# Will this change to a Trainium2 kernel pass its check?

The kernel runs 4 model parts in a row (deberta, fastc, griffin, zamba) on the 8 cores of one Trainium2 chip. It is written with Tile and Bass and kept as a source tree under src/, which a build step joins into one file. The check builds it, runs it in the instruction-level simulator with the race detector on, and compares the outputs with a reference. The source before the change passes.

## The change

~~~diff
--- a/src/common/exchange.py
+++ b/src/common/exchange.py
@@ -15,6 +15,11 @@
 def receive(k, ticket, hold=False):
     sem, n, dst = ticket
     k.cc.wait_inc(sem, n, acquire=[dst], block_collective=hold)
+def signal(k, release):
+    sem = next_sem(k)
+    return sem, k.cc.remote_sem_update_broadcast(sem, release=[t[:] for t in release]).ins.remote_sem_inc()
+def hold(k, ticket):
+    k.cc.wait_inc(*ticket, block_collective=True)
 def gather(k, dst, src, pattern, **sizes):
     receive(k, send(k, dst, src, pattern, **sizes))
 def scatter(k, dst, src, pattern):
--- a/src/common/heads.py
+++ b/src/common/heads.py
@@ -45,6 +45,7 @@
         for c in range(B):
             mm = nc.tensor.matmul(out, lhsT=pt[h % 2][:, c, :], rhs=values[:, c, h * E : h * E + E], start=c == 0, stop=c == B - 1)
         mm.then_inc(k.mixed, 1)
+    nc.scalar.preload_act_table(ACT.Exp)
     score(0)
     score(1)
     maximum(0)
--- a/src/common/mlp.py
+++ b/src/common/mlp.py
@@ -1,6 +1,7 @@
 def up(k, n, b, blocks, chunks, weights, xT, hid, func, bias, T):
     p, a, v, g = n
     nc = k.nc
+    nc.scalar.preload_act_table(func)
     nc.tensor.wait_ge(k.dve, v)
     nc.tensor.wait_ge(k.act, a)
     for h in range(blocks):
--- a/src/deberta/ffn.py
+++ b/src/deberta/ffn.py
@@ -1,5 +1,6 @@
 from concourse import mybir
 from src.common import mlp, norm
+from src.common.vectors import turn_rows
 from src.fastc import load as f_load
 from src.deberta.config import C, D, DOWN, EPS, FF, FIRST, HALVES, T, UP, WO
 ACT = mybir.ActivationFunctionType
@@ -31,6 +32,8 @@
         return ws.view(FIRST + DOWN + h // C, C, D)[:, h % C, :]
     mlp.up(k, n, 0, BLOCKS, C, w_up, k["x1T"], k["hidT"], ACT.Gelu_apprx_tanh, k["cols0"][:, 30:54], T)
     n = f_load.keep_small(k, n)
+    k.nc.tensor.wait_ge(k.got[1], 96 + 16 * 23)
+    n = turn_rows(k, n, k["vrows2"], k["cols2"], 7)
     begin = lambda out, f: norm.begin_turned(k, out, k["x1T"][:, f.start // 128 : f.stop // 128, :], k["row_bdown"][:, f])
     n = mlp.down(k, n, 0, BLOCKS, w_down, k["hidT"], begin, 4, HALVES, T)
     n = norm.stats(k, n, [k.bank(4 + i)[0:T, 0:w] for i, (_, w) in enumerate(HALVES)], n[0] - 1)
--- a/src/fastc/conv.py
+++ b/src/fastc/conv.py
@@ -7,6 +7,7 @@
 def gated(k, n, ws):
     p, a, v, g = n
     nc, w, at = k.nc, ws.view(FIRST + PW1, C, 1024), COLS["b_pw1"]
+    nc.scalar.preload_act_table(ACT.Sigmoid)
     nc.tensor.wait_ge(k.dve, v)
     nc.tensor.wait_ge(k.act, a)
     for j in range(C):
@@ -33,6 +34,7 @@
 def convolve(k, n, ws):
     p, a, v, g = n
     nc, ps = k.nc, k.bank(0)[0:OWN, :]
+    nc.scalar.preload_act_table(ACT.Silu)
     nc.tensor.wait_ge(k.dve, v)
     for c in range(C):
         for j in range(TAPS):
--- a/src/fastc/plan.py
+++ b/src/fastc/plan.py
@@ -31,7 +31,7 @@
     ("f_pt1", (128, BLOCKS, T), BF),
     ("y1", (128, D), BF),
 ]
-PREPARED = "vrows1 fropein frope4 cols1 rope rot"
+PREPARED = "vrows1 vrows2 fropein frope4 cols1 cols2 rope rot"
 FIRST_PART = "y0 fx fnorm fhT fhid fraw ft1 ft2 f_qT f_diag f_rows cols1 rope rot"
 ATTENTION = "fx f_qT fmix fmixT wide_g wide_b f_p0 f_p1 f_pt0 f_pt1 f_keys f_values f_rows cols1"
 REST = "fx ftmp fnorm fhT fhid fu fu2 fsig wide_g wide_b y1 f_diag f_rows edge cols1"
@@ -55,10 +55,10 @@
         ws.load(FIRST + i, parts[i], done)
     nc.sync.wait_ge(k.pe, n[0])
     ws.load(FIRST + 3, parts[3], done, 16)
-    for j in range(4):
+    for j in range(2):
         nc.sync.wait_ge(k.upped, 6 * j + 6)
         ws.load(FIRST + 4 + j, parts[4 + j], done, 16)
-    nc.sync.wait_ge(k.pe, n[0] + 5)
-    for j in range(4):
-        ws.load(FIRST + 8 + j, parts[8 + j], done, 16)
+def load_rest(k, ws, done):
+    for i, part in enumerate(loads(k.ins)[6:]):
+        ws.load(FIRST + 6 + i, part, done)
 
--- a/src/griffin/gates.py
+++ b/src/griffin/gates.py
@@ -10,6 +10,7 @@
 def gates(k, n, ws):
     p, a, v, g = n
     nc = k.nc
+    nc.scalar.preload_act_table_set("exp_and_others")
     for j, (at, width) in enumerate(((2 * KC * A, 2 * B), (0, A), (KC * A, A))):
         w = part(ws, WRI, at, KC, width)
         for c in range(KC):
@@ -37,6 +38,7 @@
         nc.vector.wait_ge(k.act, at + 3)
         ti = view("ti", tile)
         nc.vector.scalar_tensor_tensor(out=ti, in0=ti, scalar=1.0, in1=view("uc", tile), op0=ALU.add, op1=ALU.mult).then_inc(k.dve, 1)
+    nc.scalar.preload_act_table(ACT.Sqrt)
     for i, tile in enumerate((1, 0)):
         nc.scalar.wait_ge(k.dve, v + 3 * i + 2)
         nc.scalar.activation(out=view("root", tile), in_=view("root", tile), func=ACT.Sqrt).then_inc(k.act, 1)
--- a/src/griffin/inproj.py
+++ b/src/griffin/inproj.py
@@ -41,6 +41,5 @@
     ps_y = project(k, ya, 2, A)
     nc.scalar.wait_ge(k.pe, p + 5)
     nc.scalar.activation(out=k["g_sidea"][:], in_=ps_y, func=ACT.Gelu_apprx_tanh, bias=column(k, "b_y", 0)).then_inc(k.act, 1)
-    nc.scalar.activation(out=k["g_c"][0:1, 9:10], in_=k["half"][0:1, 0:1], func=ACT.Exp).then_inc(k.act, 1)
-    return p + 5, a + 4, v + 3, g + 2
+    return p + 5, a + 3, v + 3, g + 2
 
--- a/src/griffin/mlp.py
+++ b/src/griffin/mlp.py
@@ -3,21 +3,24 @@
 from src.griffin.plan import gate, part, up
 ALU = mybir.AluOpType
 ACT = mybir.ActivationFunctionType
+def row_scales(k, n):
+    p, a, v, g = n
+    nc, rs = k.nc, k["g_rs"][:]
+    nc.tensor.matmul(k.bank(7), lhsT=k["ones32"][0:8, :], rhs=k["g_ss8"][:], start=True, stop=True).then_inc(k.pe, 1)
+    nc.scalar.wait_ge(k.pe, p + 1)
+    nc.scalar.activation(out=rs, in_=k.bank(7), func=ACT.Ln, scale=1.0 / D, bias=k["g_c"][:, 8:9]).then_inc(k.act, 1)
+    nc.scalar.wait_ge(k.act, a + 1)
+    nc.scalar.activation(out=rs, in_=rs, func=ACT.Exp, scale=-0.5).then_inc(k.act, 1)
+    nc.vector.wait_ge(k.act, a + 2)
+    return p + 1, a + 2, v, g
 def hidden(k, n, m, ws, done):
     p, a, v, g = n
     nc, at, rs = k.nc, 2 * m, k["g_rs"][:]
+    nc.scalar.preload_act_table(ACT.Gelu_apprx_tanh)
     for j, w in enumerate((gate, up)):
         for c in range(8):
             mm = nc.tensor.matmul(k.bank(at + j), lhsT=w(ws, c)[:, m * 128 : m * 128 + 128], rhs=k["g_x2"][:, c, :], start=c == 0, stop=c == 7)
         mm.then_inc(k.pe, 1)
-    if m == 0:
-        nc.tensor.matmul(k.bank(7), lhsT=k["ones32"][0:8, :], rhs=k["g_ss8"][:], start=True, stop=True).then_inc(k.pe, 1)
-        nc.scalar.wait_ge(k.pe, p + 3)
-        nc.scalar.activation(out=rs, in_=k.bank(7), func=ACT.Ln, scale=1.0 / D, bias=k["g_c"][:, 8:9]).then_inc(k.act, 1)
-        nc.scalar.wait_ge(k.act, a + 1)
-        nc.scalar.activation(out=rs, in_=rs, func=ACT.Exp, scale=-0.5).then_inc(k.act, 1)
-        a += 2
-        nc.vector.wait_ge(k.act, a)
     nc.vector.wait_ge(k.pe, p + 1)
     nc.vector.tensor_tensor(out=k["g_gate"][:], in0=k.bank(at), in1=rs, op=ALU.mult).then_inc(k.dve, 1)
     nc.scalar.wait_ge(k.dve, v + 1)
@@ -28,7 +31,7 @@
     nc.vector.wait_ge(k.pe, p + 2)
     nc.vector.tensor_tensor(out=k[f"g_hid{m}own"][:], in0=k["g_gate"][:], in1=k.bank(at + 1), op=ALU.mult).then_inc(k.dve, 1)
     done[(k.dve, v + 3)] = [k[f"g_hid{m}own"][:]]
-    return p + (3 if m == 0 else 2), a + 1, v + 3, g
+    return p + 2, a + 1, v + 3, g
 def down(k, n, ws, done):
     p, a, v, g = n
     nc, w, ps = k.nc, part(ws, UD, 4 * FF, 24, 128), k.bank(6)
@@ -48,6 +51,6 @@
     nc.scalar.wait_ge(k.pe, p + 2)
     nc.scalar.copy(out=k["y2rows"][:], in_=rows.rearrange("p (j f) -> p j f", f=128)).then_inc(k.act, 1)
     done[(k.act, a + 1)] = [k["y2rows"][:]]
-    nc.scalar.activation(out=k["g_c"][0:1, 9:10], in_=k["ones32"][0:1, 0:1], func=ACT.Ln).then_inc(k.act, 1)
-    return p + 2, a + 2, v + 2, g
+    nc.scalar.preload_act_table_set("natural_log_exp_and_others")
+    return p + 2, a + 1, v + 2, g
 
--- a/src/griffin/outproj.py
+++ b/src/griffin/outproj.py
@@ -23,7 +23,7 @@
     nc.scalar.wait_ge(k.pe, p + 2)
     nc.scalar.copy(out=k["g_ssrow"][:], in_=row).then_inc(k.act, 1)
     done[(k.act, a + 2)] = [k["g_ssrow"][:]]
-    nc.scalar.activation(out=k["g_c"][0:1, 9:10], in_=k["ones32"][0:1, 0:1], func=ACT.Ln).then_inc(k.act, 1)
+    nc.scalar.preload_act_table_set("natural_log_exp_and_others")
     done[(k.dve, v + 1)] = [k["g_x2b"][:]]
-    return p + 2, a + 3, v + 2, g
+    return p + 2, a + 2, v + 2, g
 
--- a/src/schedule.py
+++ b/src/schedule.py
@@ -2,10 +2,10 @@
 from src.common import exchange
 from src.common.arena import BF, Kit
 from src.common.consts import build_consts, place_consts
-from src.common.exchange import gather, receive, scatter, send
+from src.common.exchange import gather, hold, receive, scatter, send, signal
 from src.common.section import close, section
 from src.common.stream import Stream
-from src.common.vectors import load_rows, turn_rows
+from src.common.vectors import load_rows
 from src.deberta import attention as d_attention
 from src.deberta import ffn as d_ffn
 from src.deberta import load as d_load
@@ -45,8 +45,7 @@
         k.t[f"y{i}all"] = k.nc.dram_tensor(f"y{i}all", list(outs[i].shape), BF)
     stack.enter_context(tc.manual_schedule())
     with exchange.open_exchange(k, [k[n] for n in (*LANDING, "y0all", "y1all", "y2all")]):
-        y0 = deberta(k, ws)
-        fastc(k, ws, y0)
+        fastc(k, ws, deberta(k, ws))
         y2 = griffin(k, ws)
         zamba(k, ws, y2)
 def deberta(k, ws):
@@ -72,11 +71,13 @@
         nc.sync.wait_ge(k.scored, 1)
         for j in range(1, 4):
             d_load.load_bias(k, j)
-        for i in range(3, 12):
+        for i in range(3, 8):
             ws.load(i, loads[i], done)
-        load_rows(k, k["vrows2"], g_load.rows(k) + z_load.rows(k), k.got[3])
+        load_rows(k, k["vrows2"], g_load.rows(k) + z_load.rows(k), k.got[1])
         z_load.load_small(k, k.got[3])
-        done[(k.got[3], 16 * 27)] = [k["vrows2"][:], k["z_wdt"][:], k["z_heads"][:]]
+        done[(k.got[3], 16 * 4)] = [k["z_wdt"][:], k["z_heads"][:]]
+        for i in range(8, 12):
+            ws.load(i, loads[i], done)
         n = d_attention.attend(k, (0, 0, 0, 0))
         n = d_ffn.project(k, n, ws)
         f_plan.load_behind_deberta(k, ws, done, n)
@@ -84,31 +85,33 @@
         n = f_load.turn_small(k, n)
         n = d_ffn.ffn(k, n, ws)
         close(k, done, n, d_plan.MAIN + " " + f_plan.PREPARED + " ident rev ones half cols0 stat banks0 banks1 banks2 banks3")
-    return send(k, k["y0all"][:, :], k["y0"][4:100, :], "R p f -> S (R p) f")
-def fastc(k, ws, y0):
+    return signal(k, [k[name] for name in "pos0 pos1 pos2 pos3 row_bo row_bdown row_gm row_bm".split()])
+def fastc(k, ws, past_deberta):
+    nc = k.nc
     with section(k, "f_first") as done:
-        nc, loads = k.nc, g_plan.loads(k.ins)
         n = f_ffn.first_norm(k, (0, 0, 0, 0))
         n = f_ffn.half_step(k, n, 24, ws, "f1", F1UP, F1DOWN, k["y0"])
         n = f_load.diagonals(k, n)
-        for i in range(2):
-            nc.sync.wait_ge(k.upped, 32 + 8 * i)
-            ws.load(24 + i, loads[i], done)
-        nc.sync.wait_ge(k.pe, n[0])
-        ws.load(26, loads[2], done)
-        ws.load(27, loads[3], done)
+        n = z_load.constants(k, n)
+        n = g_load.diagonals(k, n)
+        n = g_load.constants(k, n)
         n = f_ffn.normed(k, n, 6, True, "a")
         n = f_qkv.qkv(k, n, ws, done)
-        n = turn_rows(k, n, k["vrows2"], k["cols2"], 7)
-        n = g_load.constants(k, n)
-        close(k, done, n, f_plan.FIRST_PART + " vrows2 cols2 g_c ident twice ones half stat w5 banks0 banks1 banks2 banks3")
-    receive(k, y0, hold=True)
-    gather(k, k["f_keys"][:], k["f_keys_own"][:].rearrange("p m t -> p (m t)"), "R p f -> S p R f")
-    gather(k, k["f_values"][:], k["f_values_own"][0:96, :], "R (c i) f -> S (R i) c f", c=6)
+        names = " cols2 g_c g_diaga g_diagb z_heads z_headf z_eps z_skip z_tri z_diag ident twice ones half stat w0 w1 w2 w3 w4 w5"
+        close(k, done, n, f_plan.FIRST_PART + names + " banks0 banks1 banks2 banks3")
+    hold(k, past_deberta)
+    keys = send(k, k["f_keys"][:], k["f_keys_own"][:].rearrange("p m t -> p (m t)"), "R p f -> S p R f")
+    values = send(k, k["f_values"][:], k["f_values_own"][0:96, :], "R (c i) f -> S (R i) c f", c=6)
+    receive(k, keys)
+    receive(k, values, hold=True)
+    gather(k, k["y0all"][:, :], k["y0"][4:100, :], "R p f -> S (R p) f")
     z_loads = z_plan.loads(k)
     with section(k, "f_attention") as done:
         n = f_attention.attend(k, (0, 0, 0, 0), ws)
         nc.sync.wait_ge(k.scored, 13)
+        f_plan.load_rest(k, ws, done)
+        for i, parts in enumerate(g_plan.loads(k.ins)):
+            ws.load(24 + i, parts, done)
         ws.load(28, z_loads[0], done)
         nc.sync.wait_ge(k.pe, n[0])
         ws.load(29, z_loads[1], done)
@@ -125,20 +128,23 @@
         ws.load(31, z_loads[3], done)
         n = f_ffn.normed(k, n, 1, False, "f2")
         n = f_ffn.half_step(k, n, 40, ws, "f2", F2UP, F2DOWN, k["fx"])
+        for i in range(2):
+            nc.sync.wait_ge(k.upped, 48 + 8 * i)
+            ws.load(32 + i, z_loads[4 + i], done)
         n = g_load.fold_in(k, n, ws)
-        n = g_load.diagonals(k, n)
         n = g_load.fold_mlp(k, n, ws)
         n = f_finish.finish(k, n)
         n = g_handover.prepare(k, n, done)
-        names = " g_diaga g_diagb cols2 ident twice ones half stat w0 w2 w3 w8 w9 w10 w11 banks0 banks1 banks2 banks3"
+        names = " cols2 ident twice ones half stat w0 w2 w3 w10 w11 banks0 banks1 banks2 banks3"
         close(k, done, n, f_plan.REST + names)
     gather(k, k["g_h"][:], k["g_hs"][:], "R p c t -> S p R c t")
     scatter(k, k["g_x1"][:], k["g_xs"][:], "R p S t -> S p R t")
 def griffin(k, ws):
     with section(k, "g_in") as done:
-        n = g_inproj.branches(k, (0, 0, 0, 0), ws, done)
-        n = z_fold.fold_in(k, n, ws, (*z_fold.PG, *z_fold.U[0:2]))
-        close(k, done, n, "g_h g_upa g_upb g_diaga g_diagb g_sidea g_sideb cols2 g_c half w0 w4 w5 w6 banks0 banks1 banks2")
+        n = z_fold.fold_in(k, (0, 0, 0, 0), ws, z_fold.U)
+        n = g_inproj.branches(k, n, ws, done)
+        n = z_fold.fold_in(k, n, ws, (*z_fold.PG, *z_fold.DT))
+        close(k, done, n, "g_h g_upa g_upb g_diaga g_diagb g_sidea g_sideb cols2 w0 w4 w5 w6 z_wdt banks0 banks1 banks2")
     gather(k, k["g_ub"][:], k["g_ucb"][0:32, :], "R (b i) t -> S (R i) b t", b=2)
     receive(k, send(k, k["g_ua"][:], k["g_uca"][:], "R p t -> S p R t"), hold=True)
     gather(k, k["y1all"][:, :], k["y1"][4:100, :], "R p f -> S (R p) f")
@@ -147,34 +153,28 @@
         n = g_gates.gates(k, (0, 0, 0, 0), ws)
         k.nc.sync.wait_ge(k.pe, 1)
         z_loads = z_plan.loads(k)
-        for i in (32, 33):
-            ws.load(i, z_loads[i - 28], done)
+        ws.load(34, z_loads[6], done)
         n = g_gates.recur(k, n, done)
-        n = z_load.constants(k, n)
-        n = z_fold.fold_in(k, n, ws, z_fold.U[2:])
+        n = z_fold.fold_in(k, n, ws, z_fold.Z)
         names = " ".join(f"g_{x}{t}" for x in ("u", "uc", "keep", "ti", "root", "trail", "side") for t in "ab")
-        close(k, done, n, names + " w1 g_c z_heads z_headf z_eps z_skip z_tri z_diag ident cols2 w5 w6 banks0 banks1")
+        close(k, done, n, names + " w1 g_c cols2 w7 w8 banks0 banks1")
     gather(k, k["g_sb"][:], k["g_gsb"][0:32, :], "R (b i) t -> S (R i) b t", b=2)
     gather(k, k["g_sa"][:], k["g_gsa"][:], "R p t -> S p R t")
     with section(k, "g_out") as done:
         n = g_outproj.project(k, (0, 0, 0, 0), ws, done)
-        close(k, done, n, "g_sa g_sb g_x1 g_x2T g_sq g_c cols2 ones ones32 w0 banks3")
+        close(k, done, n, "g_sa g_sb g_x1 g_x2T g_sq cols2 ones w0 banks3")
     gather(k, k["g_x2"][:], k["g_x2b"][:], "R p t -> S p R t")
     gather(k, k["g_ss8"][:], k["g_ssrow"][:], "R p t -> S (R p) t")
     for m in range(3):
         with section(k, f"g_hidden{m}") as done:
-            n = g_mlp.hidden(k, (0, 0, 0, 0), m, ws, done)
-            if m == 0:
-                k.nc.sync.wait_ge(k.pe, 1)
-                ws.load(34, z_loads[6], done)
-            more = (" g_ss8 ones32 g_c banks3", "", " z_wdt w7 w8 cols2")[m]
-            if m == 2:
-                n = z_fold.fold_in(k, n, ws, (*z_fold.Z, *z_fold.DT))
+            n = g_mlp.row_scales(k, (0, 0, 0, 0)) if m == 0 else (0, 0, 0, 0)
+            n = g_mlp.hidden(k, n, m, ws, done)
+            more = " g_ss8 ones32 g_c banks3" if m == 0 else ""
             close(k, done, n, f"g_x2 g_rs g_gate g_gel w2 w3 banks{m}" + more)
         gather(k, k[f"g_hid{m}"][:], k[f"g_hid{m}own"][:], "R p t -> S p R t")
     with section(k, "g_down") as done:
         n = g_mlp.down(k, (0, 0, 0, 0), ws, done)
-        close(k, done, n, "g_hid0 g_hid1 g_hid2 g_x2T y2T g_c ones32 ident w3 banks2 banks3")
+        close(k, done, n, "g_hid0 g_hid1 g_hid2 g_x2T y2T ident w3 banks2 banks3")
     receive(k, send(k, k["z_x"][:], k["y2T"][:, 0:256], "R p t -> S p R t"), hold=True)
     return send(k, k["y2all"][:, :], k["y2rows"][:], "R p j f -> S (j p) (R f)")
 def zamba(k, ws, y2):
--- a/src/zamba/inproj.py
+++ b/src/zamba/inproj.py
@@ -85,9 +85,11 @@
     into_conv(k, 3, val1, p + 5)
     nc.vector.wait_ge(k.act, a + 8)
     time_steps(k, v + 4, p + 6)
+    nc.scalar.preload_act_table(ACT.Softplus)
     nc.scalar.wait_ge(k.dve, v + 6)
     nc.scalar.activation(out=s[:, 8:16], in_=s[:, 8:16], func=ACT.Softplus).then_inc(k.act, 1)
     nc.tensor.wait_ge(k.pool, g + 1)
+    nc.scalar.preload_act_table(ACT.Silu)
     for i, name in enumerate(("z_put", "z_get")):
         ps = convolve_keys(k, i, v + 1 + i)
         nc.scalar.wait_ge(k.pe, p + 7 + i)
--- a/src/zamba/plan.py
+++ b/src/zamba/plan.py
@@ -5,8 +5,9 @@
     k.place_all(LAST + 5248 + 2048, [("z_wdt", (128, 16, H), BF), ("z_heads", (128, 3, H), BF)])
     k.place_all(GB, [("z_x", (128, 8, N), BF), ("y3all", (128, 8, 2, OWN), BF)])
     k.place_all(GA, [("z_v0", (128, 8, 2, N), BF), ("z_v1", (128, 8, 2, N), BF), ("z_ss", (128, 8, 2), F32)])
-    k.place("z_diag", (128, TAPS * TILES, 128), BF, GA + 17920)
-    k.place_all(WORK + 28736, [("z_tri", (128, 2, N), F32), ("z_skip", (128, H, E), BF), ("z_headf", (128, 3, H), F32), ("z_eps", (128, 2), F32)])
+    k.place("z_diag", (128, TAPS * TILES, 128), BF, GA + 18432)
+    k.place("z_tri", (128, 2, N), F32, WORK + 31744)
+    k.place_all(WORK + 37952, [("z_skip", (128, H, E), BF), ("z_headf", (128, 3, H), F32), ("z_eps", (128, 2), F32)])
     end = k.place_all(WORK, OWN_TENSORS)
     assert end <= WORK + 28736, end - WORK
     k.place("z_m", (128, H, 384), BF, WORK)
--- a/src/zamba/ssd.py
+++ b/src/zamba/ssd.py
@@ -40,6 +40,7 @@
     def gated(h):
         nc.vector.wait_ge(k.pe, p + OUT[h])
         nc.vector.tensor_tensor(out=own(h), in0=k.bank(6 + h % 2)[:, 0:N], in1=k["z_gate"][:, h, :], op=ALU.mult).then_inc(k.dve, 1)
+    nc.scalar.preload_act_table(ACT.Exp)
     nc.vector.wait_ge(k.dve, v)
     nc.tensor.wait_ge(k.dve, v)
     nc.tensor.wait_ge(k.act, a)
~~~

## Review

The diff moves the vrows2 load from semaphore got[3] to got[1], reorders weight loads around it in deberta of src/schedule.py, and adds a wait of 96 + 16 * 23 on got[1] in src/deberta/ffn.py. From the old deberta and fastc sections: which loads increment got[3], and in what order do the loads and the turns stand?

~~~text
$ cat -n src/schedule.py | sed -n '24,103p'
24	from src.griffin import inproj as g_inproj
25	from src.griffin import load as g_load
26	from src.griffin import mlp as g_mlp
27	from src.griffin import outproj as g_outproj
28	from src.griffin import plan as g_plan
29	from src.zamba import fold as z_fold
30	from src.zamba import inproj as z_inproj
31	from src.zamba import load as z_load
32	from src.zamba import outproj as z_outproj
33	from src.zamba import plan as z_plan
34	from src.zamba import ssd as z_ssd
35	LANDING = ("keys", "values", "f_keys", "f_values", "g_h", "g_x1", "g_ua", "g_ub", "g_sa", "g_sb", "g_x2", "g_ss8", "g_hid0", "g_hid1", "g_hid2", "z_x", "z_v0", "z_v1", "z_ss", "y3all")
36	def run(tc, ins, outs, stack):
37	    k = Kit(tc, ins, outs, stack)
38	    place_consts(k)
39	    ws = Stream(k)
40	    d_plan.place(k)
41	    f_plan.place(k)
42	    g_plan.place(k)
43	    z_plan.place(k)
44	    for i in range(3):
45	        k.t[f"y{i}all"] = k.nc.dram_tensor(f"y{i}all", list(outs[i].shape), BF)
46	    stack.enter_context(tc.manual_schedule())
47	    with exchange.open_exchange(k, [k[n] for n in (*LANDING, "y0all", "y1all", "y2all")]):
48	        y0 = deberta(k, ws)
49	        fastc(k, ws, y0)
50	        y2 = griffin(k, ws)
51	        zamba(k, ws, y2)
52	def deberta(k, ws):
53	    nc, loads = k.nc, d_plan.loads(k.ins)
54	    with section(k, "d_keys") as done:
55	        ws.load(0, loads[0], done)
56	        ws.load(1, loads[1], done)
57	        k.pid_act, k.pid_sp = nc.scalar.partition_id(), nc.sync.partition_id()
58	        d_load.load_rows(k, done)
59	        d_load.load_bias(k, 0)
60	        done[(k.got[4], 48)] = [k["pos0"][:]]
61	        ws.load(2, loads[2], done)
62	        n = build_consts(k)
63	        n = d_qkv.turn_x(k, n)
64	        n = d_qkv.keys(k, n, ws, done)
65	        n = d_qkv.queries(k, n, ws)
66	        n = d_qkv.values(k, n, ws, done)
67	        f_load.load_small(k, done)
68	        close(k, done, n, "ident twice rev ones ones32 half cols0 stat x16 xT qT vrows vrows2 w0 w1 w2 banks0 banks1 banks2 banks3")
69	    gather(k, k["keys"][:], k["keys_own"][:].rearrange("p m t -> p (m t)"), "R p f -> S p R f")
70	    gather(k, k["values"][:], k["values_own"][0:96, :], "R (c i) f -> S (R i) c f", c=6)
71	    with section(k, "d_main") as done:
72	        nc.sync.wait_ge(k.scored, 1)
73	        for j in range(1, 4):
74	            d_load.load_bias(k, j)
75	        for i in range(3, 12):
76	            ws.load(i, loads[i], done)
77	        load_rows(k, k["vrows2"], g_load.rows(k) + z_load.rows(k), k.got[3])
78	        z_load.load_small(k, k.got[3])
79	        done[(k.got[3], 16 * 27)] = [k["vrows2"][:], k["z_wdt"][:], k["z_heads"][:]]
80	        n = d_attention.attend(k, (0, 0, 0, 0))
81	        n = d_ffn.project(k, n, ws)
82	        f_plan.load_behind_deberta(k, ws, done, n)
83	        n = d_ffn.normed(k, n)
84	        n = f_load.turn_small(k, n)
85	        n = d_ffn.ffn(k, n, ws)
86	        close(k, done, n, d_plan.MAIN + " " + f_plan.PREPARED + " ident rev ones half cols0 stat banks0 banks1 banks2 banks3")
87	    return send(k, k["y0all"][:, :], k["y0"][4:100, :], "R p f -> S (R p) f")
88	def fastc(k, ws, y0):
89	    with section(k, "f_first") as done:
90	        nc, loads = k.nc, g_plan.loads(k.ins)
91	        n = f_ffn.first_norm(k, (0, 0, 0, 0))
92	        n = f_ffn.half_step(k, n, 24, ws, "f1", F1UP, F1DOWN, k["y0"])
93	        n = f_load.diagonals(k, n)
94	        for i in range(2):
95	            nc.sync.wait_ge(k.upped, 32 + 8 * i)
96	            ws.load(24 + i, loads[i], done)
97	        nc.sync.wait_ge(k.pe, n[0])
98	        ws.load(26, loads[2], done)
99	        ws.load(27, loads[3], done)
100	        n = f_ffn.normed(k, n, 6, True, "a")
101	        n = f_qkv.qkv(k, n, ws, done)
102	        n = turn_rows(k, n, k["vrows2"], k["cols2"], 7)
103	        n = g_load.constants(k, n)
~~~

Those lines show vrows2 loaded at line 77 on got[3], with 27 increments expected with z_load, and turned at line 102 in f_first; the got[1] writers were not shown. From the new got[1] wait in the diff: which lines use each got semaphore, vrows1, vrows2, keep_small, load_rows and turn_rows?

~~~text
$ grep -rnE 'k\.got|got\b.*=|vrows|def (load_rows|turn_rows|load_small|turn_small|keep_small|load_bias)|preload_act|def (section|close)|keep_small' src
src/deberta/plan.py:6:    k.place_all(LAST, [("stat", (128, 64), F32), ("y0", (128, D), BF), ("vrows", (128, 128), BF), ("vrows1", (128, 128), BF), ("vrows2", (128, 128), BF)])
src/deberta/attention.py:15:            k.nc.vector.wait_ge(k.got[4 + h // 3], 48)
src/deberta/ffn.py:33:    n = f_load.keep_small(k, n)
src/deberta/load.py:8:def load_rows(k, done):
src/deberta/load.py:11:        nc.scalar.dma_start(out=k["x16"][row : row + n, :], in_=x[bass.ds(first, n), :]).then_inc(k.got[0], 16)
src/deberta/load.py:14:        nc.scalar.dma_start(out=k["vrows"][at : at + src.shape[0], :], in_=src).then_inc(k.got[1], 16)
src/deberta/load.py:16:        nc.scalar.dma_start(out=k[name][:], in_=k.ins["deberta_" + src].rearrange("(o f) -> o f", o=1)).then_inc(k.got[3], 16)
src/deberta/load.py:17:    done[(k.got[3], 16 * len(ROWS))] = [k[name][:] for name, _ in ROWS]
src/deberta/load.py:18:def load_bias(k, j):
src/deberta/load.py:23:        nc.sync.dma_start(out=k[f"pos{j}"][T - row - n : T - row, :, :], in_=src).then_inc(k.got[4 + j], 16)
src/deberta/qkv.py:10:    nc.tensor.wait_ge(k.got[0], 48)
src/deberta/qkv.py:16:    nc.tensor.wait_ge(k.got[1], 96)
src/deberta/qkv.py:17:    nc.tensor.transpose(cols, k["vrows"][0:VECTORS, :], k["ident"][0:VECTORS, 0:VECTORS]).then_inc(k.pe, 1)
src/schedule.py:60:        done[(k.got[4], 48)] = [k["pos0"][:]]
src/schedule.py:68:        close(k, done, n, "ident twice rev ones ones32 half cols0 stat x16 xT qT vrows vrows2 w0 w1 w2 banks0 banks1 banks2 banks3")
src/schedule.py:77:        load_rows(k, k["vrows2"], g_load.rows(k) + z_load.rows(k), k.got[3])
src/schedule.py:78:        z_load.load_small(k, k.got[3])
src/schedule.py:79:        done[(k.got[3], 16 * 27)] = [k["vrows2"][:], k["z_wdt"][:], k["z_heads"][:]]
src/schedule.py:102:        n = turn_rows(k, n, k["vrows2"], k["cols2"], 7)
src/schedule.py:104:        close(k, done, n, f_plan.FIRST_PART + " vrows2 cols2 g_c ident twice ones half stat w5 banks0 banks1 banks2 banks3")
src/common/section.py:3:def section(k, name):
src/common/section.py:7:def close(k, done, n, names):
src/common/arena.py:24:        self.got = [tc.alloc_semaphore(f"got{i}") for i in range(8)]
src/common/consts.py:27:    nc.vector.memset(k["vrows2"][:], 0.0).then_inc(k.dve, 1)
src/common/vectors.py:3:def load_rows(k, tile, plan, sem):
src/common/vectors.py:7:def turn_rows(k, n, tile, cols, bank):
src/fastc/plan.py:34:PREPARED = "vrows1 fropein frope4 cols1 rope rot"
src/fastc/load.py:9:def load_small(k, done):
src/fastc/load.py:12:    load = lambda out, src: nc.scalar.dma_start(out=out, in_=src).then_inc(k.got[2], 16)
src/fastc/load.py:16:        load(k["vrows1"][at : at + src.shape[0], :], src)
src/fastc/load.py:26:    done[(k.got[2], SMALL)] = [k[name][:] for name in ("vrows1", "f_rows", "edge", "fropein")]
src/fastc/load.py:27:def turn_small(k, n):
src/fastc/load.py:33:    nc.tensor.transpose(ps[:, 0:128], k["vrows1"][:], k["ident"][:])
src/fastc/load.py:39:def keep_small(k, n):
src/zamba/load.py:16:def load_small(k, sem):
~~~

The got[1] writer is src/deberta/load.py:14, waited for in src/deberta/qkv.py:16 with 96, and another old got[3] writer is src/deberta/load.py:16. From section and close in that list: does closing a section clear semaphores such as got, which decides whether 96 still stands in got[1] during d_main?

~~~text
$ cat -n src/common/section.py | sed -n '1,60p'
1	from contextlib import contextmanager
2	@contextmanager
3	def section(k, name):
4	    done = {}
5	    with k.tc.tile_critical(name=name, done=done):
6	        yield done
7	def close(k, done, n, names):
8	    tensors = [k[name] for name in names.split()]
9	    for sem, count in zip((k.pe, k.act, k.dve, k.pool), n):
10	        if count:
11	            done.setdefault((sem, count), []).extend(t[:] for t in tensors)
~~~

Those lines show that close fills done with semaphore and count pairs and that section hands done to tile_critical; clearing was not shown there. The first hazard is whether got[1] keeps its 96. From tile_critical in line 5 of section.py: where does the library define it?

~~~text
$ grep -rnE 'def tile_critical|def preload_act_table|def remote_sem_update_broadcast|def remote_sem_inc|def load_act|def wait_inc|sem_clear|def act_table_set|block_collective|done: dict|done\.items' lib/concourse
(library or docs, not printed)
~~~

The search pointed to tile_critical at lib/concourse/tile_rust.pyi:849, preload_act_table at bass_core_rust.pyi:485 and wait_inc at tile.py:727; it did not show the clearing. From line 849: does a critical section clear its semaphores at the end, all of them or those in done?

~~~text
$ cat -n lib/concourse/tile_rust.pyi | sed -n '846,925p'
(library or docs, not printed)
~~~

The stub at tile_rust.pyi:849 gives the arguments of tile_critical and did not show clearing or ordering. What do the pages say of done and of semaphore values across critical sections?

~~~text
$ grep -rnE 'done=|`done`|tile_critical|critical section.*(semaphore|clear|zero)|preload_act_table|semaphores? .*(cleared|zero|reset)' docs
(library or docs, not printed)
~~~

The pages count the values listed in done from the section's entry and leave it to the kernel to reset an unlisted semaphore, with a sem_clear in the body or between two strict barriers, so 96 likely stands. Open hazards: the got[1] count, the constants written during f_first over live bytes, bank 7 in the new turn_rows, remote writes to f_keys behind signal, and weight slots. From keep_small beside the new turn: what do load_small, turn_small, keep_small and diagonals wait for and write?

~~~text
$ cat -n src/fastc/load.py | sed -n '1,75p'
1	import numpy as np
2	from concourse import bass, mybir
3	from src.common.vectors import by128
4	from src.deberta.load import windows
5	from src.fastc.config import C, COLS, ROWS, T, TAPS
6	from src.fastc.plan import row
7	ALU = mybir.AluOpType
8	SMALL = 16 * (17 + 6 + 1 + 6)
9	def load_small(k, done):
10	    nc = k.nc
11	    pid = k.pid_act
12	    load = lambda out, src: nc.scalar.dma_start(out=out, in_=src).then_inc(k.got[2], 16)
13	    for name, at in COLS.items():
14	        v = k.ins["fastc_" + name][:]
15	        src = v.rearrange("j (c p) -> (j c) p", p=128) if name == "taps" else by128(v)
16	        load(k["vrows1"][at : at + src.shape[0], :], src)
17	    for name in ROWS:
18	        load(row(k, name), k.ins["fastc_" + name].rearrange("(o f) -> o f", o=1))
19	    table = np.ones((8, 2), np.float32)
20	    table[0, 0] = table[7, 1] = 0.0
21	    at = nc.inline_tensor(table, name="edge_table")[bass.ds(pid, 1), :]
22	    load(k["edge"][:], bass.AP(tensor=at.tensor, offset=at.offset, ap=[[0, 128], [1, 2]]))
23	    for at, n, first in windows(pid):
24	        for i, name in enumerate(("cos", "sin")):
25	            load(k["fropein"][at : at + n, i, :], k.ins["fastc_" + name][bass.ds(first, n), :])
26	    done[(k.got[2], SMALL)] = [k[name][:] for name in ("vrows1", "f_rows", "edge", "fropein")]
27	def turn_small(k, n):
28	    p, a, v, g = n
29	    nc, ps = k.nc, k.bank16(6)
30	    nc.vector.tensor_copy(out=k["frope4"][0:T], in_=k["fropein"][0:T].unsqueeze(2).to_broadcast([T, 2, 4, 32])).then_inc(k.dve, 1)
31	    nc.tensor.wait_ge(k.dve, v + 1)
32	    nc.tensor.wait_ge(k.act, a)
33	    nc.tensor.transpose(ps[:, 0:128], k["vrows1"][:], k["ident"][:])
34	    for i in range(2):
35	        four = k["frope4"][0:T, i, :, :].rearrange("t j f -> t (j f)")
36	        mm = nc.tensor.transpose(ps[:, 128 + i * T : 128 + i * T + T], four, k["ident"][0:T, 0:T])
37	    mm.then_inc(k.pe, 1)
38	    return p + 1, a, v + 1, g
39	def keep_small(k, n):
40	    p, a, v, g = n
41	    nc, ps, ident = k.nc, k.bank16(6), k["ident"]
42	    nc.vector.wait_ge(k.pe, p)
43	    nc.vector.tensor_copy(out=k["cols1"][:], in_=ps[:, 0:128]).then_inc(k.dve, 1)
44	    for i in range(2):
45	        table = ps[:, 128 + i * T : 128 + i * T + T]
46	        nc.vector.tensor_scalar(out=k["rope"][:, i, :], in0=table, scalar1=0.125, scalar2=None, op0=ALU.mult).then_inc(k.dve, 1)
47	        nc.vector.tensor_copy(out=k["rope"][:, 2 + i, :], in_=table).then_inc(k.dve, 1)
48	    for b in (0, 64):
49	        nc.vector.tensor_scalar(out=k["rot"][:, b : b + 32], in0=ident[:, b + 32 : b + 64], scalar1=-1.0, scalar2=None, op0=ALU.mult).then_inc(k.dve, 1)
50	        nc.vector.tensor_copy(out=k["rot"][:, b + 32 : b + 64], in_=ident[:, b : b + 32]).then_inc(k.dve, 1)
51	    return p, a, v + 9, g
52	def diagonals(k, n):
53	    p, a, v, g = n
54	    for i in range(TAPS * C):
55	        at = COLS["taps"] + i
56	        k.nc.vector.tensor_scalar(out=k["f_diag"][:, i, :], in0=k["ident"][:], scalar1=k["cols1"][:, at : at + 1], scalar2=None, op0=ALU.mult).then_inc(k.dve, 1)
57	    return p, a, v + TAPS * C, g
~~~

turn_small and keep_small use bank16(6), so bank 7 is apart from them there; the got[2] loads end in SMALL and do not touch got[1]. From the diff's moved z_diag, z_tri and z_skip and its newly early constants: where do the griffin tiles lie, at which offsets, and how long is each listed tile?

~~~text
$ grep -rnE '^(LAST|WORK|GA|GB|[A-Z]+, ?[A-Z]+.*) = |^\s+k\.place|^\s+(end|at|top) = k\.place|^    \("\w+", \(|^(MAIN|NAMES|OWN|REST|ATTENTION|FIRST_PART)\b.*=|^[A-Z]+ = [0-9A-Z]+( [-+*] [0-9A-Z]+)*$' src
src/griffin/handover.py:5:EDGE, T = 4, 104
src/griffin/config.py:1:N = 512
src/griffin/config.py:2:D = 1024
src/griffin/config.py:3:A = 128
src/griffin/config.py:4:B = 32
src/griffin/config.py:5:CH = A + B
src/griffin/config.py:6:KC = 10
src/griffin/config.py:7:TAPS = 4
src/griffin/config.py:8:FF = 384
src/griffin/config.py:10:FIRST = 24
src/griffin/config.py:11:WUY, WRI, GU, UD = 0, 1, 2, 3
src/griffin/config.py:12:PART = 96
src/griffin/plan.py:4:    k.place_all(GA, [("g_h", (128, 8, 4, PART), BF), ("g_sa", (128, 8, N), BF), ("g_sb", (128, 2, N), BF), ("g_x1", (128, 8, PART), BF)])
src/griffin/plan.py:5:    k.place_all(GB, [("g_ua", (128, 8, N), BF), ("g_ub", (128, 2, N), BF)])
src/griffin/plan.py:6:    k.place_all(GB, [("g_x2", (128, 8, N), BF), ("g_ss8", (8, N), F32), ("g_hid2", (128, 8, N), BF)])
src/griffin/plan.py:7:    k.place_all(GA, [("g_hid0", (128, 8, N), BF), ("g_hid1", (128, 8, N), BF)])
src/griffin/plan.py:8:    top = k.place_all(WORK + 34304, [("g_diaga", (128, TAPS, A), BF), ("g_diagb", (128, TAPS, B), BF), ("g_hs", (128, 4, PART), BF), ("g_xs", (128, 8, PART), BF), ("g_c", (128, 16), F32)])
src/griffin/plan.py:10:    end = k.place_all(WORK, OWN_TENSORS)
src/griffin/plan.py:12:    k.place_all(WORK + 2 * 1056 + 4 * 1024, MLP_TENSORS)
src/griffin/plan.py:13:    k.place_all(LAST - 2048, [("y2T", (128, N), BF), ("y2rows", (128, 4, 128), BF)])
src/griffin/plan.py:15:    ("g_upa", (128, N + 4), BF),
src/griffin/plan.py:16:    ("g_upb", (128, N + 4), BF),
src/griffin/plan.py:17:    ("g_sidea", (128, N), BF),
src/griffin/plan.py:18:    ("g_sideb", (128, N), BF),
src/griffin/plan.py:19:    ("g_uca", (128, N), BF),
src/griffin/plan.py:20:    ("g_ucb", (128, N), BF),
src/griffin/plan.py:21:    ("g_keepa", (128, N), F32),
src/griffin/plan.py:22:    ("g_keepb", (128, N), F32),
src/griffin/plan.py:23:    ("g_tia", (128, N), F32),
src/griffin/plan.py:24:    ("g_tib", (128, N), F32),
src/griffin/plan.py:25:    ("g_roota", (128, N), F32),
src/griffin/plan.py:26:    ("g_rootb", (128, N), F32),
src/griffin/plan.py:27:    ("g_traila", (128, N), BF),
src/griffin/plan.py:28:    ("g_trailb", (128, N), BF),
src/griffin/plan.py:29:    ("g_gsa", (128, N), BF),
src/griffin/plan.py:30:    ("g_gsb", (128, N), BF),
src/griffin/plan.py:31:    ("g_x2T", (128, N), F32),
src/griffin/plan.py:32:    ("g_x2b", (128, N), BF),
src/griffin/plan.py:33:    ("g_sq", (128, N), BF),
src/griffin/plan.py:34:    ("g_ssrow", (1, N), F32),
(163 lines in all)
~~~

Those lines place g_diaga at WORK + 34304 with g_c after it, summing 1024, 256, 768, 1536 and 64 to end at WORK + 37952, where z_skip now begins, and the old z_diag base followed g_x1. The fastc tiles were not shown. From the plan hunk: where do the fastc tiles lie, and which could share WORK bytes with z_tri and z_skip?

~~~text
$ cat -n src/fastc/plan.py | sed -n '1,66p'
1	from src.common.arena import BF, F32, GB, LAST, WORK
2	from src.fastc.config import BLOCKS, C, D, FF, FIRST, OWN, ROWS, T, TAPS
3	def place(k):
4	    k.place_all(LAST + 2560, [("rope", (128, 4, T), F32), ("rot", (128, 128), BF), ("fropein", (128, 2, 32), BF), ("frope4", (128, 2, 4, 32), BF)])
5	    k.place("f_rows", (128, 2, D), BF, LAST + 5248)
6	    k.place_all(GB, [("f_keys", (128, 8, C * OWN), BF), ("f_values", (128, BLOCKS, D), BF), ("f_diag", (128, TAPS * C, 128), BF)])
7	    end = k.place_all(WORK, OWN_TENSORS)
8	    assert end <= LAST, end - WORK
9	OWN_TENSORS = [
10	    ("fx", (128, D), BF),
11	    ("ftmp", (128, D), F32),
12	    ("fnorm", (128, D), BF),
13	    ("fhT", (128, C, T), BF),
14	    ("fhid", (128, FF // 128, T), BF),
15	    ("fraw", (128, 2, C, T), BF),
16	    ("ft1", (128, C, T), F32),
17	    ("ft2", (128, C, T), F32),
18	    ("f_qT", (128, C, T), BF),
19	    ("f_keys_own", (128, C, OWN), BF),
20	    ("f_values_own", (128, D), BF),
21	    ("fu", (128, C, T), BF),
22	    ("fu2", (128, C, T), BF),
23	    ("fsig", (128, C, T), F32),
24	    ("fmix", (128, D), BF),
25	    ("fmixT", (128, C, T), BF),
26	    ("wide_g", (128, D), F32),
27	    ("wide_b", (128, D), F32),
28	    ("f_p0", (128, 768), BF),
29	    ("f_p1", (128, 768), BF),
30	    ("f_pt0", (128, BLOCKS, T), BF),
31	    ("f_pt1", (128, BLOCKS, T), BF),
32	    ("y1", (128, D), BF),
33	]
34	PREPARED = "vrows1 fropein frope4 cols1 rope rot"
35	FIRST_PART = "y0 fx fnorm fhT fhid fraw ft1 ft2 f_qT f_diag f_rows cols1 rope rot"
36	ATTENTION = "fx f_qT fmix fmixT wide_g wide_b f_p0 f_p1 f_pt0 f_pt1 f_keys f_values f_rows cols1"
37	REST = "fx ftmp fnorm fhT fhid fu fu2 fsig wide_g wide_b y1 f_diag f_rows edge cols1"
38	def row(k, name):
39	    i = ROWS.index(name)
40	    at = 32 * (i % 3)
41	    return k["f_rows"][at : at + 1, i // 3, :]
42	def loads(ins):
43	    w = lambda n: ins["fastc_w_" + n]
44	    n = C * D
45	    out = [[("", 0, 1024, w("f1up")[:, 1024 * j : 1024 * j + 1024])] for j in range(2)]
46	    out += [[("", 0, D, w("f1down")[1024 * j : 1024 * j + 1024, :])] for j in range(2)]
47	    out += [[("", 0, D, w("q")[:, :]), ("", n, D, w("k")[:, :])], [("", 0, D, w("v")[:, :]), ("", n, D, w("o")[:, :])]]
48	    out += [[("", 0, 1024, w("pw1")[:, :])], [("", 0, D, w("pw2")[:, :])]]
49	    out += [[("", 0, 1024, w("f2up")[:, 1024 * j : 1024 * j + 1024])] for j in range(2)]
50	    out += [[("", 0, D, w("f2down")[1024 * j : 1024 * j + 1024, :])] for j in range(2)]
51	    return out
52	def load_behind_deberta(k, ws, done, n):
53	    nc, parts = k.nc, loads(k.ins)
54	    for i in range(3):
55	        ws.load(FIRST + i, parts[i], done)
56	    nc.sync.wait_ge(k.pe, n[0])
57	    ws.load(FIRST + 3, parts[3], done, 16)
58	    for j in range(4):
59	        nc.sync.wait_ge(k.upped, 6 * j + 6)
60	        ws.load(FIRST + 4 + j, parts[4 + j], done, 16)
61	    nc.sync.wait_ge(k.pe, n[0] + 5)
62	    for j in range(4):
63	        ws.load(FIRST + 8 + j, parts[8 + j], done, 16)
~~~

The fastc tiles end with y1 and the WORK list starts at fx; f_keys and f_values lie at GB, and f_first also lists g_c, of the group placed from WORK + 34304. From signal's release names: where do the deberta tiles lie, and is one over GB left out of release?

~~~text
$ grep -rnE '\bG[AB]\b|WORK|^MAIN|"(pos|row_|keys|values|p0|pt0|hidT|x1T|w_)[a-z0-9A-Z]*", ?\(|f"pos|^ROWS|^COLS|VECTORS|^    for .*(enumerate|items|in \(|COLS|rows)|vrows|src = |^(C|D|T|OWN|FF|HALVES|BLOCKS|FIRST|WO|UP|DOWN)\b.*=|scored' src/deberta
src/deberta/config.py:1:D = 768
src/deberta/config.py:4:OWN = 96
src/deberta/config.py:6:T = OWN + 2 * EDGE
src/deberta/config.py:7:C = D // 128
src/deberta/config.py:8:FF = 3072
src/deberta/config.py:10:FIRST = 0
src/deberta/config.py:12:HALVES = ((0, 512), (512, 256))
src/deberta/plan.py:1:from src.common.arena import BF, F32, GA, GB, LAST, WORK
src/deberta/plan.py:4:    k.place_all(GA, [("keys", (128, 8, C * OWN), BF), ("values", (128, C, D), BF)])
src/deberta/plan.py:5:    k.place_all(GB, [(f"pos{j}", (128, 3, D), BF) for j in range(4)] + [(n, (1, D), BF) for n in ("row_bo", "row_bdown", "row_gm", "row_bm")])
src/deberta/plan.py:6:    k.place_all(LAST, [("stat", (128, 64), F32), ("y0", (128, D), BF), ("vrows", (128, 128), BF), ("vrows1", (128, 128), BF), ("vrows2", (128, 128), BF)])
src/deberta/plan.py:7:    end = k.place_all(WORK, OWN_TENSORS)
src/deberta/plan.py:8:    assert end <= LAST, end - WORK
src/deberta/plan.py:18:    ("p0", (128, D), BF),
src/deberta/plan.py:20:    ("pt0", (128, C, T), BF),
src/deberta/plan.py:25:    ("x1T", (128, C, T), BF),
src/deberta/plan.py:28:    ("hidT", (128, FF // 128, T), BF),
src/deberta/plan.py:30:MAIN = "x16 qT s0 s1 p0 p1 pt0 pt1 mix mixT norm x1T wide_gm wide_bm row_gm row_bm row_bo row_bdown hidT keys values pos0 pos1 pos2 pos3 y0"
src/deberta/attention.py:16:        return k[f"pos{h // 3}"][0:T, h % 3, :]
src/deberta/attention.py:18:    for i, (lo, w) in enumerate(HALVES):
src/deberta/ffn.py:6:BLOCKS = FF // 128
src/deberta/ffn.py:12:    for i, (lo, width) in enumerate(HALVES):
src/deberta/load.py:5:ROWS = (("row_bo", "b_o"), ("row_bdown", "b_down"), ("row_gm", "g_m"), ("row_bm", "b_m"))
src/deberta/load.py:13:        src = by128(vector[:])
src/deberta/load.py:14:        nc.scalar.dma_start(out=k["vrows"][at : at + src.shape[0], :], in_=src).then_inc(k.got[1], 16)
src/deberta/load.py:22:        src = bass.AP(tensor=at.tensor, offset=at.offset, ap=[[1, n], [1535, 3], [1, 768]])
src/deberta/load.py:23:        nc.sync.dma_start(out=k[f"pos{j}"][T - row - n : T - row, :, :], in_=src).then_inc(k.got[4 + j], 16)
src/deberta/qkv.py:4:VECTORS = 54
src/deberta/qkv.py:8:    ps, cols = k.bank16(7)[:, 0 : C * T], k.bank16(6)[:, 0:VECTORS]
src/deberta/qkv.py:17:    nc.tensor.transpose(cols, k["vrows"][0:VECTORS, :], k["ident"][0:VECTORS, 0:VECTORS]).then_inc(k.pe, 1)
src/deberta/qkv.py:19:    nc.vector.tensor_copy(out=k["cols0"][:, 0:VECTORS], in_=cols).then_inc(k.dve, 1)
src/deberta/qkv.py:38:    for half, ps in enumerate(by_feature(k, ws.view(FIRST + WK, C, D), EDGE, OWN, 0)):
src/deberta/qkv.py:49:    for i, (lo, width) in enumerate(((0, 512), (512, 256))):
src/deberta/qkv.py:64:    for half, ps in enumerate(by_feature(k, ws.view(FIRST + WQ, C, D), 0, T, 4)):
~~~

All eight deberta tiles at GB stand in signal's release list, so f_keys and f_values overlie none that is left out; the printed lines did not show how many vrows loads there are. From GA and GB in those lines: what are the region bases?

~~~text
$ grep -rnE '\b(GA|GB|LAST|WORK)\b.*=|def (next_sem|send|load_rows|turn_rows|up|down|bank)|next_sem\(|SLOT|= n$|in plan|dma_start|return sem|k\.sems|k\.bank\(|h % |ws\.view|bank16?\(|cols\[|cols\b.*(out|then)|transpose|tc\.alloc|cc\.|wait_ge\(k\.(pe|act|dve|scored|upped)' src/common
src/common/norm.py:17:    p, a, v, g = n
src/common/norm.py:19:        k.nc.vector.wait_ge(k.pe, first + i)
src/common/norm.py:23:    p, a, v, g = n
src/common/norm.py:25:    nc.vector.wait_ge(k.dve, v)
src/common/norm.py:27:    nc.vector.wait_ge(k.dve, v + 1)
src/common/norm.py:29:    nc.gpsimd.wait_ge(k.dve, v + 2)
src/common/norm.py:33:    p, a, v, g = n
src/common/norm.py:39:        nc.tensor.wait_ge(k.dve, v + i + 1)
src/common/norm.py:42:            mm = nc.tensor.transpose(k.bank16(4 + i)[:, c * rows : (c + 1) * rows], norm[:, at * 128 : at * 128 + 128], k["ident"][0:rows, 0:rows])
src/common/norm.py:46:    p, a, v, g = n
src/common/norm.py:48:    nc.vector.wait_ge(k.pe, p - 1)
src/common/norm.py:49:    nc.scalar.wait_ge(k.pe, p)
src/common/norm.py:51:        ps, at = k.bank16(4)[:, c * rows : (c + 1) * rows], c
src/common/norm.py:53:        ps, at = k.bank16(5)[:, c * rows : (c + 1) * rows], half + c
src/common/norm.py:57:    p, a, v, g = n
src/common/norm.py:62:        mm = nc.tensor.matmul(k.bank(bank + lo // 512)[0:T, 0:w], lhsT=one_row(k, row, T), rhs=row[:, lo : lo + w], start=True, stop=True)
src/common/norm.py:64:    nc.scalar.wait_ge(k.pe, p + 1)
src/common/norm.py:68:    p, a, v, g = n
src/common/norm.py:75:        nc.vector.wait_ge(k.dve, v + i + 1)
src/common/arena.py:5:SLOT = 9216
src/common/arena.py:6:SLOTS = 12
src/common/arena.py:8:CONST = RING + SLOT * SLOTS
src/common/arena.py:9:GA = CONST + 4096
src/common/arena.py:10:GB = GA + 24576
src/common/arena.py:11:WORK = GB + 24576
src/common/arena.py:12:LAST = WORK + 41312
src/common/arena.py:21:        self.pe, self.act, self.dve, self.pool = (tc.alloc_semaphore("count_" + n) for n in ("pe", "act", "dve", "pool"))
src/common/arena.py:23:            setattr(self, name, tc.alloc_semaphore(name))
src/common/arena.py:24:        self.got = [tc.alloc_semaphore(f"got{i}") for i in range(8)]
src/common/arena.py:29:            width *= n
src/common/arena.py:38:                width *= n
src/common/arena.py:43:    def bank(self, i):
src/common/arena.py:45:    def bank16(self, i):
src/common/stream.py:1:from src.common.arena import BF, RING, SLOT, SLOTS
src/common/stream.py:5:        self.sem = [k.tc.alloc_semaphore(f"weights{i}") for i in range(SLOTS)]
src/common/stream.py:6:        self.slots = [k.place(f"w{i}", (128, SLOT // 2), BF, RING + SLOT * i) for i in range(SLOTS)]
src/common/stream.py:8:        return self.slots[i % SLOTS][:, 0 : chunks * width].rearrange("p (c n) -> p c n", n=width)
src/common/stream.py:10:        nc, sem, slot, count = self.k.nc, self.sem[i % SLOTS], self.slots[i % SLOTS], before
src/common/stream.py:20:                nc.sync.dma_start(out=out, in_=piece).then_inc(sem, 16)
src/common/mlp.py:1:def up(k, n, b, blocks, chunks, weights, xT, hid, func, bias, T):
(90 lines in all)
~~~

The arena lines showed GB at GA + 24576, WORK at GB + 24576 and LAST at WORK + 41312; the lines of next_sem and turn_rows, and those of up after its head, were cut off. From turn_rows and up in the diff: which engine does each use, and which bank does turn_rows use?

~~~text
$ grep -rnE '\bblocks\b|hid\[|\(sem, 16\)|out=cols|cols\[:|tile\[|next_sem\(|enumerate\(\("(a|b|d|s|w)|^(TILES|E|H|TAPS|N) =|bank16\(bank|transpose\(.*tile|a - blocks|def (rows|load_small)\(|remote_sem' src
src/griffin/handover.py:10:        ps = k.bank16(bank)
src/griffin/config.py:1:N = 512
src/griffin/config.py:7:TAPS = 4
src/griffin/plan.py:51:def part(ws, load, at, blocks, width):
src/griffin/plan.py:52:    return ws.slots[(FIRST + load) % len(ws.slots)][:, at : at + blocks * width].rearrange("p (c n) -> p c n", n=width)
src/griffin/load.py:7:def rows(k):
src/deberta/config.py:2:H = 12
src/deberta/config.py:3:E = 64
src/common/stream.py:20:                nc.sync.dma_start(out=out, in_=piece).then_inc(sem, 16)
src/common/mlp.py:1:def up(k, n, b, blocks, chunks, weights, xT, hid, func, bias, T):
src/common/mlp.py:6:    for h in range(blocks):
src/common/mlp.py:14:        nc.scalar.activation(out=hid[:, h, :], in_=ps, func=func, bias=bias[:, h : h + 1]).then_inc(k.acted, 1)
src/common/mlp.py:15:def down(k, n, b, blocks, weights, hid, begin, bank, halves, T):
src/common/mlp.py:21:        for h in range(blocks):
src/common/mlp.py:24:            mm = nc.tensor.matmul(out, lhsT=hid[:, h, :], rhs=weights(h)[:, lo : lo + w], start=False, stop=h == blocks - 1)
src/common/vectors.py:6:        k.nc.sync.dma_start(out=tile[row : row + n, 0:w], in_=src).then_inc(sem, 16)
src/common/vectors.py:9:    ps = k.bank16(bank)[:, 0:128]
src/common/vectors.py:11:    k.nc.tensor.transpose(ps, tile[:], k["ident"][:]).then_inc(k.pe, 1)
src/common/vectors.py:13:    k.nc.vector.tensor_copy(out=cols[:], in_=ps).then_inc(k.dve, 1)
src/common/exchange.py:9:def next_sem(k):
src/common/exchange.py:13:    sem = next_sem(k)
src/common/exchange.py:14:    return sem, k.cc.remote_dma_broadcast_einops(dst, src, remote_sem=sem, repeat=pattern, sizes=sizes or None), dst
src/common/exchange.py:21:    sem = next_sem(k)
src/common/exchange.py:22:    n = k.cc.remote_dma_broadcast_einops(dst, src, remote_sem=sem, rearrange=pattern)
src/common/heads.py:4:E = 64
src/common/heads.py:5:N = 96
src/common/heads.py:30:        blocks = lambda ap: ap.rearrange("p r (c i) -> p r c i", i=16)
src/common/heads.py:35:            out=out, in_=blocks(src), func=ACT.Exp, bias=st[0:T, h : h + 1], scale=1.0 if pos is None else -1.0, accum_out=st[0:T, 16 + h : 17 + h]
src/fastc/config.py:2:H = 8
src/fastc/config.py:3:E = 64
src/fastc/config.py:9:TAPS = 9
src/fastc/load.py:9:def load_small(k, done):
src/zamba/config.py:1:N = 256
src/zamba/config.py:4:H = 4
src/zamba/config.py:5:E = 128
src/zamba/config.py:7:TAPS = 4
src/zamba/config.py:12:TILES = 6
src/zamba/load.py:7:def rows(k):
src/zamba/load.py:16:def load_small(k, sem):
src/zamba/load.py:17:    load = lambda out, src: k.nc.sync.dma_start(out=out, in_=src).then_inc(sem, 16)
(41 lines in all)
~~~

The last result showed turn_rows on tensor and vector, using the bank passed in, and hid signalled through k.acted; its 41st line was cut, so the number of z_load small loads was not shown, and the bank of up was not shown either. Does the check on the changed kernel agree that the counts and orders hold?

## Verdict

1. The change moves vrows2 to got[1], turns it in deberta, builds constants in f_first, delays weights and y0, and preloads ACT tables.
2. got[1]: qkv.py:16 waits for 96. The old 27 equals 23 plus 4, matching 96 + 16 * 23; the four small loads were not seen. Sync waits for scored 1 before the new loads, likely after PE passed 96.
3. Memory: z_diag is 4 * 6 * 256 = 6144, and 18432 + 6144 = 24576 ends at GB. With D 512 (likely), fastc tiles end at WORK + 31744; z_tri adds 2048, ending at 33792, below 34304. z_skip, z_headf and z_eps, placed from 37952, end below y2T at 39264.
4. Remote f_keys and f_values overlie GB; signal releases all eight deberta tiles placed there.
5. Slots: load_rest follows scored 13, likely incremented by PE after deberta and f_first; w8 and w9 wait for upped 48 and 56, as f2 starts at 40.
6. Bank 7: turn_small holds bank 6, down uses 4 and 5; the bank of up was not read, so this stays open but likely clear. The exchange's next_sem and the waits in branches also stay open.
7. The heaviest risk is the got[1] count, and it likely comes out right.

Forecast: passes.

## The check

~~~text
tile_stack_deberta_fastc_griffin_zamba.py: 40 modules, 1826 lines
Relative error of output 0 in the simulator: 3.781e-03
Relative error of output 1 in the simulator: 5.708e-03
Relative error of output 2 in the simulator: 8.512e-03
Relative error of output 3 in the simulator: 9.629e-03
1 passed
~~~

## What the pass rests on

The run passed with all four outputs compared, so the got[1] count of 96 + 16 * 23 was reached. The wait in src/deberta/ffn.py appears the one order between the vrows2 loads and the transpose. From the printed line 20 of stream.py: does a weight view add waits on PE that could order those loads too?

~~~text
$ cat -n src/common/stream.py | sed -n '1,40p'
1	from src.common.arena import BF, RING, SLOT, SLOTS
2	class Stream:
3	    def __init__(self, k):
4	        self.k = k
5	        self.sem = [k.tc.alloc_semaphore(f"weights{i}") for i in range(SLOTS)]
6	        self.slots = [k.place(f"w{i}", (128, SLOT // 2), BF, RING + SLOT * i) for i in range(SLOTS)]
7	    def view(self, i, chunks, width):
8	        return self.slots[i % SLOTS][:, 0 : chunks * width].rearrange("p (c n) -> p c n", n=width)
9	    def load(self, i, parts, done, before=0):
10	        nc, sem, slot, count = self.k.nc, self.sem[i % SLOTS], self.slots[i % SLOTS], before
11	        for kind, at, pitch, src in parts:
12	            if kind == "b":
13	                pieces = [(slot[:, at : at + src.shape[2]], src)]
14	            else:
15	                src = src.rearrange("c p n -> p c n") if kind == "a" else src.rearrange("(c p) n -> p c n", p=128)
16	                start = at // pitch * pitch
17	                dst = slot[:, start : start + src.shape[1] * pitch].rearrange("p (c n) -> p c n", n=pitch)
18	                pieces = [(dst[:, :, at - start : at - start + src.shape[2]], src)]
19	            for out, piece in pieces:
20	                nc.sync.dma_start(out=out, in_=piece).then_inc(sem, 16)
21	                count += 16
22	        done.pop((sem, before), None)
23	        done[(sem, count)] = [slot[:]]
24	        return count
~~~

The wait in src/deberta/ffn.py stands ahead of the call of turn_rows, whose transpose reads the whole of the vrows2 tile. From line 11 of vectors.py in the earlier result: do load_rows and turn_rows hold another wait on the loads that would keep the order if the got[1] wait went?

~~~text
$ cat -n src/common/vectors.py | sed -n '1,30p'
1	def by128(ap):
2	    return ap.rearrange("(c p) -> c p", p=128)
3	def load_rows(k, tile, plan, sem):
4	    for row, src in plan:
5	        n, w = src.shape
6	        k.nc.sync.dma_start(out=tile[row : row + n, 0:w], in_=src).then_inc(sem, 16)
7	def turn_rows(k, n, tile, cols, bank):
8	    p, a, v, g = n
9	    ps = k.bank16(bank)[:, 0:128]
10	    k.nc.tensor.wait_ge(k.dve, v)
11	    k.nc.tensor.transpose(ps, tile[:], k["ident"][:]).then_inc(k.pe, 1)
12	    k.nc.vector.wait_ge(k.pe, p + 1)
13	    k.nc.vector.tensor_copy(out=cols[:], in_=ps).then_inc(k.dve, 1)
14	    return p + 1, a, v + 1, g
~~~

Stream.view adds no wait, and turn_rows waits on k.dve before its transpose and on k.pe before its copy, so neither file orders the 23 row loads with the transpose. Does removing the got[1] wait from src/deberta/ffn.py, and nothing else, make the race detector report the transpose of vrows2 against those loads?

The wait for 96 + 16 * 23 on got[1] in src/deberta/ffn.py makes the tensor engine wait until all vrows2 row loads, issued by the sync engine in src/common/vectors.py line 6, have landed. In turn_rows the tensor engine waits on k.dve alone before its transpose. Without the line nothing read orders the loads with the transpose, which reads the whole tile in the same section. The kernel should fail with a data race on vrows2 between the tensor engine's read and a row load.

~~~diff
--- a/src/deberta/ffn.py
+++ b/src/deberta/ffn.py
@@ -32,7 +32,6 @@
         return ws.view(FIRST + DOWN + h // C, C, D)[:, h % C, :]
     mlp.up(k, n, 0, BLOCKS, C, w_up, k["x1T"], k["hidT"], ACT.Gelu_apprx_tanh, k["cols0"][:, 30:54], T)
     n = f_load.keep_small(k, n)
-    k.nc.tensor.wait_ge(k.got[1], 96 + 16 * 23)
     n = turn_rows(k, n, k["vrows2"], k["cols2"], 7)
     begin = lambda out, f: norm.begin_turned(k, out, k["x1T"][:, f.start // 128 : f.stop // 128, :], k["row_bdown"][:, f])
     n = mlp.down(k, n, 0, BLOCKS, w_down, k["hidT"], begin, 4, HALVES, T)
~~~

Data race: the race detector should report RaceCondition on vrows2, between the tensor engine's transpose in turn_rows at src/common/vectors.py line 11 and a DMA write from load_rows at line 6.

~~~text
tile_stack_deberta_fastc_griffin_zamba.py: 40 modules, 1825 lines
E   concourse.bass_interp.WorkerRaceCondition: Worker process crashed during simulation: 1 (exit code 1), 2 (exit code 1), 3 (exit code 1), 4 (exit code 1), 5 (exit code 1), 6 (exit code 1), 7 (exit code 1), 8 (exit code 1)
E   Worker 1 raised bass_rust.RaceCondition: Single-core race (core 0)
E   READ(timed_kernel/vrows2_130) without proper synchronization with prior op WRITE(timed_kernel/vrows2_130) that updates got1 to 112, but this READ only waited on got1 >= 96. The prior op is SDMA packets on HWDGE queue of SP (qSPDynamicHW) engines 0,1,2,3,4,5,6,7 (#20 on engine 0).
E   Prior Instruction I-474 :  SP DMACopy wait:S[count_pe]>=8 out=[dt.bfloat16@timed_kernel/vrows2_130_set:[[128, 8], [1, 128]]] in=[dt.bfloat16@griffin_g_a_set:[[128, 8], [1, 128]]] queue=qSPDynamicHW mode=Copy oob_is_err=True cce_op=AluOpType.bypass single_packet=False ant_dge_precooked=True  update:S[got1]+=16 layer=timed_kernel
E   Current Instruction I-1097 :  PE Matmult wait:S[count_dve]>=38 out=[dt.bfloat16@banks3_set+1024:[[2048, 128], [1, 128]]] in=[dt.bfloat16@timed_kernel/ident_94_set:[[128, 128], [1, 128]], dt.bfloat16@timed_kernel/vrows2_130_set:[[128, 128], [1, 128]]] start_tensor_calc=True stop_tensor_calc=True is_transpose=True tile_size=(128, 128) tile_position=(0, 0)  update:S[count_pe]++1 layer=timed_kernel
E   Prior WRITE AP: PhysicalAccessPattern(ap=[[128, 8], [1, 128]], offset=0, dtype=dt.bfloat16, dynamic_ap_info=None, memref='timed_kernel/vrows2_130', memsetref='timed_kernel/vrows2_130_set', shape_register=None, bass_ap=None)
E   Current READ AP: PhysicalAccessPattern(ap=[[128, 128], [1, 128]], offset=0, dtype=dt.bfloat16, dynamic_ap_info=None, memref='timed_kernel/vrows2_130', memsetref='timed_kernel/vrows2_130_set', shape_register=None, bass_ap=None)
E   Shadow view of prior WRITE:300
E   Shadow view of current READ:797
E   Prior Instruction Traceback:
E     File "test_sim_stack_deberta_fastc_griffin_zamba.py", line 1161, in test_tile_stack_deberta_fastc_griffin_zamba
E       _rtest()
E     File "test_sim_stack_deberta_fastc_griffin_zamba.py", line 867, in test_tile_stack_deberta_fastc_griffin_zamba
E       _ret = tile_stack_deberta_fastc_griffin_zamba_kernel(tc, ins, outs)
E     File "src/main.py:11, in tile_stack_deberta_fastc_griffin_zamba_kernel
E       schedule__run(tc, ins, outs, stack)
E     File "src/schedule.py:48, in schedule__run
E       schedule__fastc(k, ws, schedule__deberta(k, ws))
E     File "src/schedule.py:76, in schedule__deberta
E       common_vectors__load_rows(k, k["vrows2"], griffin_load__rows(k) + zamba_load__rows(k), k.got[1])
E     File "src/common/vectors.py:6, in common_vectors__load_rows
E       k.nc.sync.dma_start(out=tile[row : row + n, 0:w], in_=src).then_inc(sem, 16)
E   Current Instruction Traceback:
E     File "test_sim_stack_deberta_fastc_griffin_zamba.py", line 1161, in test_tile_stack_deberta_fastc_griffin_zamba
E       _rtest()
E     File "test_sim_stack_deberta_fastc_griffin_zamba.py", line 867, in test_tile_stack_deberta_fastc_griffin_zamba
E       _ret = tile_stack_deberta_fastc_griffin_zamba_kernel(tc, ins, outs)
E     File "src/main.py:11, in tile_stack_deberta_fastc_griffin_zamba_kernel
E       schedule__run(tc, ins, outs, stack)
E     File "src/schedule.py:48, in schedule__run
E       schedule__fastc(k, ws, schedule__deberta(k, ws))
E     File "src/schedule.py:86, in schedule__deberta
E       n = deberta_ffn__ffn(k, n, ws)
E     File "src/deberta/ffn.py:35, in deberta_ffn__ffn
E       n = common_vectors__turn_rows(k, n, k["vrows2"], k["cols2"], 7)
E     File "src/common/vectors.py:11, in common_vectors__turn_rows
E       k.nc.tensor.transpose(ps, tile[:], k["ident"][:]).then_inc(k.pe, 1)
E   caused by RuntimeError: in instruction I-1097: OpDebugInfo(OpDebugInfoData { op_name: None, tensorizer_id: None, filename: Some("tile_stack_deberta_fastc_griffin_zamba.py"), lineno: Some(159), bass_funcname: Some("common_vectors__turn_rows"), kernel_name: Some("test_tile_stack_deberta_fastc_griffin_zamba:timed_kernel"), 
E   (The other workers' errors are in this exception's `raised`, and on stderr.)
1 failed
~~~

## Why

In the changed kernel, src/schedule.py loads vrows2 on got[1] in d_main, and src/deberta/ffn.py turns it in that section. There, the tensor engine's wait for 96 + 16 * 23 on got[1] precedes the transpose in src/common/vectors.py line 11. With that wait alone removed, the run ended in RaceCondition: the transpose had waited only on got1 >= 96, while an SP row load updated got1 to 112. The 96 of src/deberta/qkv.py line 16 thus did not cover the new loads. The runs do not isolate the moved tiles, the weight slots or the signal that replaced the early y0 send.

The transpose of vrows2 held with its loads listed in done of an earlier section, or waited for by full count in its own, and failed with neither.

Read before the verdict: src/schedule.py:24-103, src/common/section.py:1-60, lib/concourse/tile_rust.pyi:846-925, src/fastc/load.py:1-75, src/fastc/plan.py:1-66.
